# Will this change to a Trainium2 kernel pass its check?

The kernel runs 3 model parts in a row (switch, bloom560, glmedge) on the 8 cores of one Trainium2 chip. It is written with Tile and Bass and kept as a source tree under src/, which a build step joins into one file. The check builds it, runs it in the instruction-level simulator with the race detector on, and compares the outputs with a reference. The source before the change passes.

## The change

~~~diff
--- a/src/bloom560/sections.py
+++ b/src/bloom560/sections.py
@@ -32,11 +32,11 @@
         biases = prepare.biases(k)
         warm(k, 3, 14)
         rest(k, "z2t")
-        load.load_up(k, (6,))
+        load.load_up(k, (5, 6))
         k.dve.wait(k.nc.sync, biases)
         load.load_up(k, (2, 7))
         load.load_row_biases(k)
-        load.load_down(k, range(4))
+        load.load_down(k, range(3))
         attention.attention(k, biases)
 def feed(k):
     nc = k.nc
@@ -49,7 +49,7 @@
         gain = glm_load.load_gain(k)
         touch(k, pe="wo2 wu2_0 wu2_3 wu2_6 wu2_2 wu2_7 wd2_0 wd2_1", act="hid2", dve="z3 h3t")
         rest(k, "mix2")
-        late = load.load_down(k, range(4, 8))
+        late = load.load_down(k, range(3, 8))
         outproj.begin(k)
         warm(k, 2, 4)
         ticks = outproj.project(k)
@@ -60,8 +60,6 @@
         finished(k, k.dve, "own3")
         gelu = mlp.up(k, ready)
         finished(k, k.pe, *(f"wu2_{i}" for i in range(8)))
-        k.pe.wait(nc.sync, k.pe.n)
-        glm_load.load_down(k)
         nc.scalar.preload_act_table_set(LN_EXP)
         fold = glm_mlp.Fold(k, loaded)
         fold.multiply("gate")
--- a/src/common/stream.py
+++ b/src/common/stream.py
@@ -20,5 +20,5 @@
     for sem, count in tickets:
         engine.wait_ge(sem, count)
 def rest(k, name):
-    k.stream.load(getattr(k.a, name), k.a.first_column(name)[0:1, :], k.ins["bloom560_b_o"][0:1].unsqueeze(0))
+    k.stream.load(getattr(k.a, name), k.a.first_column(name)[1:2, :], k.ins["bloom560_b_o"][0:1].unsqueeze(0))
 
--- a/src/glmedge/load.py
+++ b/src/glmedge/load.py
@@ -8,7 +8,6 @@
         got[name] = [st.load(tile, tile[:, h, :, :], w[h, :, :, :]) for h in range(2)]
     return got
 def load_down(k):
-    w = k.ins["glmedge_w_down"][:, :].rearrange("(k p) f -> p k f", p=128)
-    for i in range(0, 6, 2):
-        k.stream.load(k.a.wd3, k.a.wd3[:, i : i + 2, :], w[:, i : i + 2, :])
+    w = k.ins["glmedge_w_down"][:, :].rearrange("(k p) (h f) -> h p k f", p=128, h=2)
+    return [k.stream.load(k.a.wd3, k.a.wd3[:, :, 1024 * h : 1024 * h + 1024], w[h, :, :, :]) for h in range(2)]
 
--- a/src/glmedge/mlp.py
+++ b/src/glmedge/mlp.py
@@ -60,9 +60,11 @@
     a = k.a
     for n in range(4):
         k.nc.tensor.matmul(a.bank(BANKS[n]), a.own3[0:32, :], a.y1b[0:32, 512 * (n % 2) : 512 * (n % 2) + 512], start=True, stop=False)
-def down(k, hid):
+def down(k, hid, got):
     nc, a, pe = k.nc, k.a, k.pe
     for n in range(4):
+        if n % 2 == 0:
+            landed(nc.tensor, got[n // 2])
         for m in range(FT):
             k.dve.wait(nc.tensor, hid[m // 4])
             last = nc.tensor.matmul(a.bank(BANKS[n]), a.hid3[:, m, :], a.wd3[:, m, 512 * n : 512 * n + 512], start=False, stop=m == FT - 1)
--- a/src/glmedge/sections.py
+++ b/src/glmedge/sections.py
@@ -1,7 +1,7 @@
 from src.common.order import finished, section
 from src.common.stream import rest
 from src.common.warm import touch, warm
-from src.glmedge import mlp
+from src.glmedge import load, mlp
 def feed(k):
     with section(
         k, "glm_mlp",
@@ -11,12 +11,14 @@
     ):
         k.nc.scalar.preload_act_table_set("silu_and_others")
         touched = touch(k, pe="w3g own3 y1b", act="x4 gate3", dve="part3_0", spare=4)
+        rest(k, "z4")
+        got = load.load_down(k)
         mlp.residual(k)
         warm(k, 3, 5)
         turned = mlp.turn(k)
         k.pe.wait(k.nc.sync, k.pe.n)
         warm(k, 3, 3)
-        mlp.down(k, mlp.gate_up(k, turned, touched))
+        mlp.down(k, mlp.gate_up(k, turned, touched), got)
 def finish(k):
     with section(k, "glm_sum", pe="ps same16 parts3_0 parts3_1 zeros", act="ps zeros y2_1", dve="ps y2_1"):
         touch(k, pe="same16", dve="y2_0", spare=4)
--- a/src/schedule.py
+++ b/src/schedule.py
@@ -25,10 +25,11 @@
         exchange(k, [(a.got2[:], a.mix2[:])], rearrange=HEADS)
         y0.send()
         bloom.feed(k)
+        on_rank0(k, y0.store)
         exchange(k, [(a.x4n[:], a.z4[1:32:2, :])], repeat="R j f -> S (R j) f")
         y1.send()
         glm.feed(k)
-        on_rank0(k, lambda: (y0.store(), y1.own()))
+        on_rank0(k, y1.own)
         exchange(k, [(a.parts3_0[:], a.part3_0[:]), (a.parts3_1[:], a.part3_1[:])], rearrange="R (S j) f -> S (R j) f", sizes=dict(j=16))
         glm.finish(k)
         y2.own()
--- a/src/switch/sections.py
+++ b/src/switch/sections.py
@@ -129,7 +129,7 @@
         rest(k, "sent")
         got_down = load.load_expert(k, "down")
         bloom_load.load_out_projection(k)
-        bloom_load.load_up(k, (3, 4, 5))
+        bloom_load.load_up(k, (3, 4))
         ready = experts.compaction(k)
         aside = prepare.alongside(k)
         hid = experts.gate_up(k, ready, aside)
~~~

## Review

The change moves weight loads between sections, alters rest, and moves y0.store; src/bloom560/sections.py holds several of the changed hunks. In which order do its sections issue rest, the up and down loads, and the glm_load.load_down that the change removes?

~~~text
$ cat -n src/bloom560/sections.py | sed -n '1,76p'
1	from src.bloom560 import attention, front, load, mlp, outproj, prepare
2	from src.common.kernel import ACTF
3	from src.common.norm import LN_EXP
4	from src.common.order import finished, section
5	from src.common.stream import rest
6	from src.common.warm import touch, warm
7	from src.glmedge import front as glm_front
8	from src.glmedge import load as glm_load
9	from src.glmedge import mlp as glm_mlp
10	from src.switch import combine
11	def begin(k):
12	    with section(
13	        k, "bloom_norm",
14	        pe="ps comb back_in ident z2 zeros",
15	        act="ps zeros y0b mv2 z2t",
16	        dve="ps y0b st2 mv2 z2",
17	    ):
18	        touch(k, pe="comb", act="z2t", dve="y0b z2")
19	        k.act.wait(k.nc.scalar, k.act(k.nc.scalar.activation(k.a.y0b[:, 767:768], k.a.zeros[:, 0:1], ACTF.Copy)))
20	        front.norm(k, *combine.combine(k))
21	        finished(k, k.dve, "z2t")
22	def attend(k):
23	    with section(
24	        k, "bloom_attention",
25	        pe="ps ident vrows wraw2 ba2 wext2 bx2 wqkv2 zall2_0 zall2_1 vt2 qa2 qb2 k2 p2 pt2 v2 nat2 zeros",
26	        act="ps zeros bias2 qa2 vt2 v2 s2 negm2 p2 pt2 mix2",
27	        dve="ps cols bias2 qa2 qb2 k2 v2 alibi2 negm2 s2 pt2 rec2 nat2 mix2",
28	        pool="strip3",
29	    ):
30	        glm_front.constants(k)
31	        touch(k, pe="wqkv2", act="qa2 vt2 v2 p2", dve="k2 qb2 s2 mix2")
32	        biases = prepare.biases(k)
33	        warm(k, 3, 14)
34	        rest(k, "z2t")
35	        load.load_up(k, (6,))
36	        k.dve.wait(k.nc.sync, biases)
37	        load.load_up(k, (2, 7))
38	        load.load_row_biases(k)
39	        load.load_down(k, range(4))
40	        attention.attention(k, biases)
41	def feed(k):
42	    nc = k.nc
43	    with section(
44	        k, "bloom_mlp",
45	        pe="ps zeros ones brow2 ident y0b got2 wo2 z3 h3t hid2 y1b " + " ".join(f"wd2_{i}" for i in range(8)),
46	        act="ps zeros mv2 shift2 z3 h3t gm2f bm2f hid2 cols r3 gate3",
47	        dve="g3 g3f w3u",
48	    ):
49	        gain = glm_load.load_gain(k)
50	        touch(k, pe="wo2 wu2_0 wu2_3 wu2_6 wu2_2 wu2_7 wd2_0 wd2_1", act="hid2", dve="z3 h3t")
51	        rest(k, "mix2")
52	        late = load.load_down(k, range(4, 8))
53	        outproj.begin(k)
54	        warm(k, 2, 4)
55	        ticks = outproj.project(k)
56	        k.pe.wait(nc.sync, ticks[-1])
57	        loaded = glm_load.load_gate_up(k) | {"g": gain}
58	        ready = outproj.norm(k, ticks)
59	        glm_front.own_rows(k)
60	        finished(k, k.dve, "own3")
61	        gelu = mlp.up(k, ready)
62	        finished(k, k.pe, *(f"wu2_{i}" for i in range(8)))
63	        k.pe.wait(nc.sync, k.pe.n)
64	        glm_load.load_down(k)
65	        nc.scalar.preload_act_table_set(LN_EXP)
66	        fold = glm_mlp.Fold(k, loaded)
67	        fold.multiply("gate")
68	        finished(k, k.act, "w3g")
69	        fold.multiply("up")
70	        finished(k, k.act, "g3f", "w3u")
71	        fold.add("gate", range(8))
72	        done = mlp.down(k, gelu, late)
73	        warm(k, 3, 10)
74	        glm_front.scale(k, glm_front.round_rows(k, done, lambda: fold.add("up", range(4))))
75	        finished(k, k.dve, *"ps st2 mv2 shift2 z3 h3t gm2f bm2f junk3 r3 strip3 w3g z4".split())
76	        fold.add("up", range(4, 8))
~~~

bloom_mlp loads wd3 after the wait at line 63 on k.pe.n, which follows the release of wu2_0 to wu2_7 at line 62; attend loads up parts at 35 and 37 and down parts at 39. How are SBUF addresses for these tiles set in src/bloom560/plan.py?

~~~text
$ cat -n src/bloom560/plan.py | sed -n '1,23p'
1	from src.common.arena import A0, BF, F32, W0, WD2, WO2, WQ2, WU2, stack
2	PLAN = {
3	    **{f"wd2_{c}": (WD2 + 8192 * c, [4, 1024], BF) for c in range(8)},
4	    **{f"wu2_{c}": (WU2 + 8192 * c, [4096], BF) for c in range(8)},
5	    **stack(WO2, ("wo2", [8, 1024], BF)),
6	    **stack(WQ2, ("wraw2", [3, 6, 128], BF), ("wqkv2", [6, 3, 128], BF), end=A0),
7	    **stack(WU2 + 16_384, ("wext2", [3, 6, 128], BF), end=WU2 + 21_504),
8	    **stack(W0 + 40_960, ("s2", [2, 1024], F32), ("p2", [2, 1024], BF), ("pt2", [2, 1024], BF), end=W0 + 57_344),
9	    **stack(W0 + 57_344, ("alibi2", [2, 1024], F32), end=WU2),
10	    **stack(
11	        A0,
12	        ("y0b", [768], BF), ("z2", [768], BF), ("z2t", [2, 6, 64], BF), ("qa2", [1024], BF), ("qb2", [1024], BF), ("k2", [1024], BF),
13	        ("vt2", [1024], BF), ("v2", [8, 2, 65], BF), ("nat2", [4, 64], BF), end=A0 + 22_016,
14	    ),
15	    **stack(A0 + 22_016, ("zall2_0", [8, 6, 64], BF), ("zall2_1", [8, 6, 64], BF), ("mix2", [8, 128], BF), ("got2", [8, 128], BF)),
16	    **stack(A0 + 22_016, ("hid2", [32, 128], BF), ("h3t", [8, 128], BF), ("z3", [1024], BF)),
17	    **stack(A0 + 38_944, ("y1b", [1024], BF), ("brow2", [2, 1024], BF), end=A0 + 45_088),
18	    **stack(
19	        A0 + 47_136,
20	        ("slope2", [2], BF), ("ga2", [6], BF), ("ba2", [6], BF), ("gx2", [6], BF), ("bx2", [6], BF), ("ga2f", [6], F32), ("gx2f", [6], F32),
21	        ("gm2", [8], BF), ("bm2", [8], BF), ("gm2f", [8], F32), ("bm2f", [8], F32), ("negm2", [16], F32), ("rec2", [8], F32), ("bias2", [4], F32), ("st2", [4, 6], F32), ("mv2", [2], F32), ("shift2", [1], F32), end=A0 + 48_160,
22	    ),
23	}
~~~

Which tiles does src/glmedge/plan.py place, and does it give wd3 or z4 fixed offsets?

~~~text
$ cat -n src/glmedge/plan.py | sed -n '1,16p'
1	from src.common.arena import A0, BF, F32, WO2, WU2, stack
2	PLAN = {
3	    **stack(WO2, ("w3g", [2, 8, 768], BF), ("w3u", [2, 8, 768], BF), end=A0 + 22_016),
4	    **stack(WU2, ("wd3", [6, 2048], BF)),
5	    **stack(A0 + 22_016, ("part3_0", [1024], BF), ("part3_1", [1024], BF), ("parts3_0", [1024], BF), ("parts3_1", [1024], BF)),
6	    **stack(A0 + 22_016, ("z4", [1024], BF)),
7	    **stack(WU2 + 24_576, ("y2all_0", [1024], BF), ("y2all_1", [1024], BF), ("y2_0", [1024], BF), ("y2_1", [1024], BF)),
8	    **stack(A0 + 30_208, ("hid3", [6, 128], BF), ("gate3", [768], F32), ("x4", [8, 128], BF), ("junk3", [512], BF), end=A0 + 38_400),
9	    **stack(A0 + 45_088, ("x4n", [1024], BF)),
10	    **stack(
11	        A0 + 38_400,
12	        ("own3", [128], BF), ("r3", [2], F32), ("g3", [2, 8], BF), ("g3f", [2, 8], F32),
13	        end=A0 + 38_944,
14	    ),
15	    **stack(A0 + 48_160, ("strip3", [240], BF)),
16	}
~~~

Lines 3 to 6 of src/glmedge/plan.py put wd3 at WU2 with 6 rows of 2048 BF16, over wu2_0 to wu2_2, and z4 at A0+22016, on top of part3_0. What does the changed rest do in src/common/stream.py, and what does load return and wait on?

~~~text
$ cat -n src/common/stream.py | sed -n '1,23p'
1	RING = 16
2	class Stream:
3	    def __init__(self, tc):
4	        self.queue = tc.nc.sync
5	        self.ring = [tc.alloc_semaphore(f"load{i}") for i in range(RING)]
6	        self.next, self.counts, self.done = 0, [0] * RING, {}
7	    def reset(self):
8	        self.counts, self.done = [0] * RING, {}
9	    def load(self, tensor, out, in_):
10	        i = self.next
11	        self.next = (i + 1) % RING
12	        sem = self.ring[i]
13	        if self.counts[i]:
14	            self.queue.wait_ge(sem, self.counts[i])
15	        self.queue.dma_start(out=out, in_=in_).then_inc(sem, 16)
16	        self.counts[i] += 16
17	        self.done.setdefault((sem, self.counts[i]), []).append(tensor[:])
18	        return sem, self.counts[i]
19	def landed(engine, *tickets):
20	    for sem, count in tickets:
21	        engine.wait_ge(sem, count)
22	def rest(k, name):
23	    k.stream.load(getattr(k.a, name), k.a.first_column(name)[0:1, :], k.ins["bloom560_b_o"][0:1].unsqueeze(0))
~~~

The two plans placed z4, part3_0 and hid2 all at A0+22016. How does src/common/arena.py define WU2, A0, first_column and the tiles?

~~~text
$ cat -n src/common/arena.py | sed -n '1,40p'
1	from concourse import mybir
2	BF, F32, I32 = mybir.dt.bfloat16, mybir.dt.float32, mybir.dt.int32
3	SIZE = {BF: 2, F32: 4, I32: 4}
4	BYTES = 210_944
5	W0 = 0
6	WD2, WU2, WO2, WQ2 = 0, 65_536, 131_072, 147_456
7	A0 = 158_208
8	C0 = 206_848
9	def nbytes(free, dtype):
10	    n = SIZE[dtype]
11	    for x in free:
12	        n *= x
13	    return n
14	class Arena:
15	    def __init__(self, tc, *plans):
16	        nc = tc.nc
17	        nc.alloc_sbuf_tensor("arena", [128, BYTES], mybir.dt.uint8)
18	        base = nc.sbuf_base - BYTES
19	        self.plan = {}
20	        for plan in plans:
21	            for name, (offset, free, dtype) in plan.items():
22	                assert name not in self.plan and offset % 32 == 0 and offset + nbytes(free, dtype) <= BYTES, name
23	                self.plan[name] = (offset, free, dtype)
24	                setattr(self, name, nc.alloc_sbuf_tensor_at(name, [128, *free], dtype, offset=base + offset))
25	        self.ps = nc.alloc_psum_tensor("ps", [128, 4096], F32)
26	    def first_column(self, name):
27	        column = getattr(self, name)[:]
28	        while len(column.shape) > 2:
29	            column = column[:, 0]
30	        return column[:, 0:1]
31	    def bank(self, b, n=1, dtype=F32):
32	        view = self.ps[:, 512 * b : 512 * (b + n)]
33	        return view if dtype == F32 else view.bitcast(dtype)
34	def stack(base, *items, end=BYTES):
35	    plan, at = {}, base
36	    for name, free, dtype in items:
37	        plan[name] = (at, free, dtype)
38	        at += -(-nbytes(free, dtype) // 32) * 32
39	    assert at <= end, (items[-1][0], at, end)
40	    return plan
~~~

The sections use section, finished, touch and rest as ordering tools. What does src/common/order.py emit for section and finished?

~~~text
$ cat -n src/common/order.py | sed -n '1,32p'
1	from contextlib import contextmanager
2	class Counter:
3	    def __init__(self, tc, name, engine):
4	        self.sem, self.engine, self.n = tc.alloc_semaphore(name), engine, 0
5	        self.seen = {}
6	    def __call__(self, ins, by=1):
7	        ins.then_inc(self.sem, by)
8	        self.n += by
9	        return self.n
10	    def wait(self, engine, tick):
11	        if tick > self.seen.get(engine, 0):
12	            engine.wait_ge(self.sem, tick)
13	            self.seen[engine] = tick
14	    def reset(self):
15	        self.n, self.seen = 0, {}
16	def finished(k, counter, *names):
17	    k.early.setdefault((counter.sem, counter.n), []).extend(getattr(k.a, x)[:] for x in names)
18	@contextmanager
19	def section(k, name, **uses):
20	    counters = dict(pe=k.pe, act=k.act, dve=k.dve, pool=k.pool)
21	    for c in counters.values():
22	        c.reset()
23	    k.stream.reset()
24	    k.early, done = {}, {}
25	    with k.tc.tile_critical(name=name, done=done):
26	        yield
27	        for which, names in uses.items():
28	            c = counters[which]
29	            assert c.n, (name, which)
30	            done.setdefault((c.sem, c.n), []).extend(getattr(k.a, x)[:] for x in names.split())
31	        for key, tensors in (*k.early.items(), *k.stream.done.items()):
32	            done.setdefault(key, []).extend(tensors)
~~~

The down function in src/glmedge/mlp.py now waits on landed with got. Is landed imported there, and what do Fold, turn and gate_up wait on?

~~~text
$ cat -n src/glmedge/mlp.py | sed -n '1,80p'
1	from src.common.arena import BF
2	from src.common.kernel import ACTF, ALU
3	from src.common.order import finished
4	from src.common.stream import landed
5	from src.glmedge.config import FT, KT
6	BANKS = (0, 1, 2, 7)
7	class Fold:
8	    def __init__(self, k, loaded):
9	        self.k, self.loaded, self.ticks = k, loaded, {}
10	        landed(k.nc.vector, *loaded["g"])
11	        self.gain = k.dve(k.nc.vector.tensor_copy(k.a.g3f[:], k.a.g3[:]))
12	    def multiply(self, name):
13	        k, s = self.k, self.k.nc.scalar
14	        k.dve.wait(s, self.gain)
15	        landed(s, self.loaded[name][0])
16	        w = k.a.w3g if name == "gate" else k.a.w3u
17	        self.ticks[name] = [k.act(s.activation(w[:, 0, t, :], w[:, 0, t, :], ACTF.Copy, scale=k.a.g3f[:, 0, t : t + 1])) for t in range(KT)]
18	    def add(self, name, tiles):
19	        k, v = self.k, self.k.nc.vector
20	        if 0 in tiles:
21	            landed(v, self.loaded[name][1])
22	        w = k.a.w3g if name == "gate" else k.a.w3u
23	        for t in tiles:
24	            k.act.wait(v, self.ticks[name][t])
25	            last = v.scalar_tensor_tensor(w[:, 0, t, :], w[:, 1, t, :], k.a.g3f[:, 1, t : t + 1], w[:, 0, t, :], op0=ALU.mult, op1=ALU.add)
26	        k.dve(last)
27	def turn(k):
28	    nc, a, act = k.nc, k.a, k.act
29	    ticks = []
30	    for half, bank in enumerate((5, 6)):
31	        out = a.bank(bank, dtype=BF)[:, 0:512]
32	        for t in range(4):
33	            last = nc.tensor.transpose(out[:, 128 * t : 128 * t + 128], a.x4n[:, 4 * half + t :: KT], a.ident[:])
34	        k.pe.wait(nc.scalar, k.pe(last))
35	        ticks.append(act(nc.scalar.copy(a.x4[:, 4 * half : 4 * half + 4, :], out.rearrange("p (k r) -> p k r", k=4))))
36	    return ticks
37	def gate_up(k, turned, touched):
38	    nc, a, pe, v, s, dve, act = k.nc, k.a, k.pe, k.nc.vector, k.nc.scalar, k.dve, k.act
39	    hid = a.hid3[:].rearrange("p m t -> p (m t)")
40	    ticks = []
41	    for i, w in enumerate((a.w3g, a.w3u)):
42	        for first, n in ((0, 4), (4, 2)):
43	            if first:
44	                k.dve.wait(nc.tensor, touched)
45	            for m in range(first, first + n):
46	                out = a.bank(3 + 2 * i + first // 4)[:, 128 * (m % 4) : 128 * (m % 4) + 128]
47	                for t in range(KT):
48	                    act.wait(nc.tensor, turned[i or t // 4])
49	                    last = nc.tensor.matmul(out, w[:, 0, t, 128 * m : 128 * m + 128], a.x4[:, t, :], start=t == 0, stop=t == KT - 1)
50	            tick = pe(last)
51	            pe.wait(v if i else s, tick)
52	            lo, hi = 128 * first, 128 * (first + n)
53	            if i == 0:
54	                gate = act(s.activation(a.gate3[:, lo:hi], a.bank(3 + first // 4)[:, 0 : hi - lo], ACTF.Silu))
55	            else:
56	                act.wait(v, gate)
57	                ticks.append(dve(v.tensor_tensor(hid[:, lo:hi], a.gate3[:, lo:hi], a.bank(5 + first // 4)[:, 0 : hi - lo], op=ALU.mult)))
58	    return ticks
59	def residual(k):
60	    a = k.a
61	    for n in range(4):
62	        k.nc.tensor.matmul(a.bank(BANKS[n]), a.own3[0:32, :], a.y1b[0:32, 512 * (n % 2) : 512 * (n % 2) + 512], start=True, stop=False)
63	def down(k, hid):
64	    nc, a, pe = k.nc, k.a, k.pe
65	    for n in range(4):
66	        for m in range(FT):
67	            k.dve.wait(nc.tensor, hid[m // 4])
68	            last = nc.tensor.matmul(a.bank(BANKS[n]), a.hid3[:, m, :], a.wd3[:, m, 512 * n : 512 * n + 512], start=False, stop=m == FT - 1)
69	        eng, c, copy = (nc.scalar, k.act, nc.scalar.copy) if n % 2 else (nc.vector, k.dve, nc.vector.tensor_copy)
70	        pe.wait(eng, pe(last))
71	        c(copy((a.part3_1 if n // 2 else a.part3_0)[:, 512 * (n % 2) : 512 * (n % 2) + 512], a.bank(BANKS[n])))
72	        if n == 1:
73	            finished(k, k.act, "part3_0")
74	            finished(k, k.dve, "part3_0")
75	def add_up(k, half):
76	    nc, a, pe = k.nc, k.a, k.pe
77	    parts, y2 = ((a.parts3_0, a.y2_0), (a.parts3_1, a.y2_1))[half]
78	    for n in range(2):
79	        cols, out = slice(512 * n, 512 * n + 512), a.bank(BANKS[2 * half + n])[0:16, :]
80	        tick = pe(nc.tensor.matmul(out, a.same16[:], parts[:, cols], start=True, stop=True))
~~~

Line 4 of src/glmedge/mlp.py imports landed; line 71 writes part3_0 whole, over z4's bytes, while rest drops the ticket that load returns for z4, so no wait in glm_mlp names it. Which partitions and columns does touch write in src/common/warm.py, and what does spare do?

~~~text
$ cat -n src/common/warm.py | sed -n '1,16p'
1	from src.common.kernel import ACTF
2	def warm(k, bank, n):
3	    out = k.a.bank(bank) if isinstance(bank, int) else bank
4	    for _ in range(n):
5	        k.nc.tensor.matmul(out, k.a.zeros[:, 0:128], k.a.zeros[:], start=True, stop=True)
6	def touch(k, pe="", act="", dve="", bank=7, spare=6):
7	    nc, column = k.nc, k.a.first_column
8	    for name in pe.split():
9	        nc.tensor.matmul(k.a.bank(bank)[0:1, 0:1], column(name), k.a.zeros[:, 0:1], start=True, stop=True)
10	    for names, eng, c, row in ((act, nc.scalar, k.act, 0), (dve, nc.vector, k.dve, 32)):
11	        cells = [column(name) for name in names.split()] + [k.a.bank(spare)[row : row + 1, 0:1]]
12	        for cell in cells:
13	            rows = slice(0, 128) if cell.shape[0] == 128 else slice(row, row + 1)
14	            last = eng.activation(cell, k.a.zeros[rows, 0:1], ACTF.Copy) if eng is nc.scalar else eng.memset(cell, 0.0)
15	        c.wait(eng, c(last))
16	    return k.dve.n
~~~

The source showed hazards: the z4 rest against the part3_0 writes at the same bytes, wd3 over wu2_0 to wu2_2 without line 63's wait, and wu2_5 and wd2_3 loaded later. Where do the docs define tile_critical and its entry waits?

~~~text
$ grep -rnE tile_critical docs
(library or docs, not printed)
~~~

Line 11 of src/common/warm.py takes a tile's first column, with all 128 partitions, as the cell, and line 14 memsets that whole cell on DVE, so the DVE touch of part3_0 covers partition 1. docs/trainium-docs/programming-models/02-tile.md lines 118 to 140 treat critical sections. What waits does Tile place at entry with done?

~~~text
$ cat -n docs/trainium-docs/programming-models/02-tile.md | sed -n '112,175p'
(library or docs, not printed)
~~~

The page states that Tile adds no waits between the instructions of a tile_critical body; the z4 rest and the touch memset of part3_0 share one body, and no wait seen so far orders them. Does src/bloom560/mlp.py pair late tickets with wd2_3 correctly?

~~~text
$ cat -n src/bloom560/mlp.py | sed -n '1,35p'
1	from src.bloom560.config import FT, KT
2	from src.bloom560.outproj import HALVES, row_bias
3	from src.common.columns import turned
4	from src.common.kernel import ACTF
5	def up(k, ready):
6	    nc, a, pe, act, s = k.nc, k.a, k.pe, k.act, k.nc.scalar
7	    ticks = []
8	    for g in range(FT // 4):
9	        bank = a.bank(3 + g % 4)
10	        if g >= 4:
11	            act.wait(nc.tensor, ticks[g - 4])
12	        for m in range(4 * g, 4 * g + 4):
13	            for t in range(KT):
14	                if g == 0:
15	                    ready[t][0].wait(nc.tensor, ready[t][1])
16	                w = getattr(a, f"wu2_{t}")
17	                last = nc.tensor.matmul(bank[:, 128 * (m % 4) : 128 * (m % 4) + 128], w[:, 128 * m : 128 * m + 128], a.h3t[:, t, :], start=t == 0, stop=t == KT - 1)
18	        pe.wait(s, pe(last))
19	        for m in range(4 * g, 4 * g + 4):
20	            last = s.activation(a.hid2[:, m, :], bank[:, 128 * (m % 4) : 128 * (m % 4) + 128], ACTF.Gelu_apprx_tanh, bias=turned(a, "bloom560_b_up", m))
21	        ticks.append(act(last))
22	    return ticks
23	def down(k, ticks, late):
24	    nc, a = k.nc, k.a
25	    done = []
26	    for lo, hi in HALVES:
27	        row_bias(k, 1, lo)
28	        for m in range(FT):
29	            k.act.wait(nc.tensor, ticks[m // 4])
30	            if lo == 0 and m % 4 == 0 and m // 4 in late:
31	                nc.tensor.wait_ge(*late[m // 4])
32	            w = getattr(a, f"wd2_{m // 4}")
33	            last = nc.tensor.matmul(a.ps[:, lo:hi], a.hid2[:, m, :], w[:, m % 4, lo:hi], start=False, stop=m == FT - 1, skip_group_check=True)
34	        done.append(k.pe(last))
35	    return done
~~~

late now holds five tickets, for range(3, 8). What does load_down in src/bloom560/load.py return, in how many transfers, and what does load_up read for part 5?

~~~text
$ cat -n src/bloom560/load.py | sed -n '1,36p'
1	from src.common import columns
2	from src.common.kernel import src
3	def load_qkv(k, zeros):
4	    st, a, ins = k.stream, k.a, k.ins
5	    k.pool.wait(k.nc.sync, zeros)
6	    for i, name in enumerate("qkv"):
7	        w = ins[f"bloom560_w_{name}"]
8	        st.load(a.wraw2, a.wraw2[:, i, :, :], w[0:768, :].rearrange("(p k) c -> p k c", p=128))
9	        st.load(a.wext2, a.wext2[0:42, i, :, :], w[768:1020, :].rearrange("(p k) c -> p k c", p=42))
10	        st.load(a.wext2, a.wext2[42:43, i, 0:4, :], w[1020:1024, :].rearrange("(p k) c -> p k c", p=1))
11	    for ext, name in ((a.gx2, "bloom560_g_a"), (a.bx2, "bloom560_b_a")):
12	        columns.direct(k, ext, name, 6, first=768, rows=42)
13	        st.load(ext, ext[42:43, 0:4], ins[name][1020:1024].rearrange("(p k) -> p k", p=1))
14	def load_vectors(k):
15	    st, a, ins = k.stream, k.a, k.ins
16	    for tile, name in ((a.ga2, "bloom560_g_a"), (a.ba2, "bloom560_b_a")):
17	        columns.direct(k, tile, name, 6)
18	    for tile, name in ((a.gm2, "bloom560_g_m"), (a.bm2, "bloom560_b_m")):
19	        columns.direct(k, tile, name, 8)
20	    st.load(a.slope2, a.slope2[:], src(ins["bloom560_slope"], 0, (0, 128), (1, 2)))
21	def load_out_projection(k):
22	    w = k.ins["bloom560_w_o"][:, :].rearrange("(k p) c -> p k c", p=128)
23	    for i in range(0, 8, 4):
24	        k.stream.load(k.a.wo2, k.a.wo2[:, i : i + 4, :], w[:, i : i + 4, :])
25	def load_up(k, chunks):
26	    w = k.ins["bloom560_w_up"][:, :].rearrange("(p k) f -> p k f", p=128)
27	    for c in chunks:
28	        tile = getattr(k.a, f"wu2_{c}")
29	        k.stream.load(tile, tile[:], w[:, c, :])
30	def load_down(k, chunks):
31	    w = k.ins["bloom560_w_down"][:, :].rearrange("(c k p) f -> c p k f", p=128, k=4)
32	    tiles = {c: getattr(k.a, f"wd2_{c}") for c in chunks}
33	    return {c: k.stream.load(tile, tile[:], w[c, :, :, :]) for c, tile in tiles.items()}
34	def load_row_biases(k):
35	    for i, name in enumerate(("b_o", "b_down")):
36	        k.stream.load(k.a.brow2, k.a.brow2[0:1, i, :], k.ins[f"bloom560_{name}"][:].unsqueeze(0))
~~~

warm.py lines 11 and 14 make the DVE touch cover partition 1 of part3_0, the bytes of the new z4 rest. Does the check report this pair as a race?

## Verdict

1. The change moves the wd3 load from bloom_mlp into glm_mlp, after a new rest of z4. It also loads wu2_5 and wd2_3 later, moves rest to partition 1 and stores y0 earlier.
2. wd3: src/glmedge/plan.py line 4 puts it over wu2_0 to wu2_2. Line 62 of src/bloom560/sections.py lists these under the PE count, so Tile orders the load at the section edge; down waits on got. Closed.
3. wd2_3: load_down returns a dict by chunk, and src/bloom560/mlp.py lines 30 and 31 wait on it. wu2_5 starts at 65536 + 8192 * 5 = 106496; its load is listed in stream.done, so Tile orders the later PE reads. Closed.
4. z4 and part3_0 both start at A0 + 22016 (src/glmedge/plan.py lines 5 and 6). Before, no SP write touched those bytes inside glm_mlp. Now rest writes partition 1, column 0, by DMA, while touch (warm.py lines 11 to 14) memsets part3_0's column on all 128 rows, and mlp.py line 71 copies over it. Tile adds no waits between the instructions of one body. Nothing in glm_mlp takes the rest's ticket. The SP write and DVE memset are unordered both ways. This weighs most and fires: a data race.

Forecast: data race.

## The check

~~~text
tile_stack_switch_bloom560_glmedge.py: 40 modules, 1745 lines
E   concourse.bass_interp.WorkerRaceCondition: Worker process crashed during simulation: 2 (exit code 1), 4 (exit code 1), 6 (exit code 1)
E   Worker 2 raised bass_rust.RaceCondition: Single-core race (core 1)
E   WRITE(timed_kernel/z4_242) without proper synchronization with prior op WRITE(timed_kernel/part3_0_238) which is DVE instruction #260, but this WRITE is only synchronized with DVE instructions through #255. The current op is SDMA packets on HWDGE queue of SP (qSPDynamicHW) engines 0 (#83 on engine 0).
E   Prior Instruction I-3521 : DVE Memset wait:S[DMAHOSTGEN3_88]>=32 out=[dt.bfloat16@timed_kernel/part3_0_238_set:[[1024, 128], [1, 1]]] mode=Const constant=0  layer=timed_kernel
E   Current Instruction I-3524 :  SP DMACopy wait:S[DMAHOSTGEN3_88]>=32 out=[dt.bfloat16@timed_kernel/z4_242_set+1024:[[1024, 1], [1, 1]]] in=[dt.bfloat16@bloom560_b_o_set:[[1, 1], [1, 1]]] queue=qSPDynamicHW mode=Copy oob_is_err=True cce_op=AluOpType.bypass single_packet=False ant_dge_precooked=True  update:S[load2]+=16 layer=timed_kernel
E   Prior WRITE AP: PhysicalAccessPattern(ap=[[1024, 128], [1, 1]], offset=0, dtype=dt.bfloat16, dynamic_ap_info=None, memref='timed_kernel/part3_0_238', memsetref='timed_kernel/part3_0_238_set', shape_register=None, bass_ap=None)
E   Current WRITE AP: PhysicalAccessPattern(ap=[[1024, 1], [1, 1]], offset=1024, dtype=dt.bfloat16, dynamic_ap_info=None, memref='timed_kernel/z4_242', memsetref='timed_kernel/z4_242_set', shape_register=None, bass_ap=None)
E   Shadow view of prior WRITE:1288
E   Shadow view of current WRITE:1802
E   Prior Instruction Traceback:
E     File "test_sim_stack_switch_bloom560_glmedge.py", line 1161, in test_tile_stack_switch_bloom560_glmedge
E       _rtest()
E     File "test_sim_stack_switch_bloom560_glmedge.py", line 867, in test_tile_stack_switch_bloom560_glmedge
E       _ret = tile_stack_switch_bloom560_glmedge_kernel(tc, ins, outs)
E     File "src/main.py:29, in tile_stack_switch_bloom560_glmedge_kernel
E       schedule__run(k)
E     File "src/schedule.py:31, in schedule__run
E       glmedge_sections__feed(k)
E     File "src/glmedge/sections.py:13, in glmedge_sections__feed
E       touched = common_warm__touch(k, pe="w3g own3 y1b", act="x4 gate3", dve="part3_0", spare=4)
E     File "src/common/warm.py:14, in common_warm__touch
E       last = eng.activation(cell, k.a.zeros[rows, 0:1], common_kernel__ACTF.Copy) if eng is nc.scalar else eng.memset(cell, 0.0)
E   Current Instruction Traceback:
E     File "test_sim_stack_switch_bloom560_glmedge.py", line 1161, in test_tile_stack_switch_bloom560_glmedge
E       _rtest()
E     File "test_sim_stack_switch_bloom560_glmedge.py", line 867, in test_tile_stack_switch_bloom560_glmedge
E       _ret = tile_stack_switch_bloom560_glmedge_kernel(tc, ins, outs)
E     File "src/main.py:29, in tile_stack_switch_bloom560_glmedge_kernel
E       schedule__run(k)
E     File "src/schedule.py:31, in schedule__run
E       glmedge_sections__feed(k)
E     File "src/glmedge/sections.py:14, in glmedge_sections__feed
E       common_stream__rest(k, "z4")
E     File "src/common/stream.py:23, in common_stream__rest
E       k.stream.load(getattr(k.a, name), k.a.first_column(name)[1:2, :], k.ins["bloom560_b_o"][0:1].unsqueeze(0))
E     File "src/common/stream.py:15, in load
E       self.queue.dma_start(out=out, in_=in_).then_inc(sem, 16)
E   caused by RuntimeError: in instruction I-3524: OpDebugInfo(OpDebugInfoData { op_name: None, tensorizer_id: None, filename: Some("tile_stack_switch_bloom560_glmedge.py"), lineno: Some(92), bass_funcname: Some("common_stream__Stream.load"), kernel_name: Some("test_tile_stack_switch_bloom560_glmedge:timed_kernel"), 
E   (The other workers' errors are in this exception's `raised`, and on stderr.)
1 failed
~~~

## Finding the cause

The check confirmed the pair: the SP write of z4 is unordered with the DVE memset of part3_0, and both print the same wait, DMAHOSTGEN3_88 >= 32. Can SP be held by the touch's own tick in place of a write to z4, so that the wd3 loads still start behind the z4 sends?

The message names DVE Memset I-3521 on part3_0 (touch, src/glmedge/sections.py line 13, through src/common/warm.py line 14) and SP DMACopy I-3524 on z4 (the new rest, line 14). src/glmedge/plan.py lines 5 and 6 place both tiles at A0 + 22016. The memset covers 128 rows of the first column; the DMA writes row 1 of it. Both wait for DMAHOSTGEN3_88 >= 32 but not for each other, since both stand in the body of glm_mlp and Tile adds no waits between the instructions of one body. Line 14, added by the change, set it off. The memset already carries the wait that rest was likely added to give SP, so SP can wait for the DVE tick that touch puts on its last memset, behind this one.

~~~diff
--- a/src/glmedge/sections.py
+++ b/src/glmedge/sections.py
@@ -11,7 +11,7 @@
     ):
         k.nc.scalar.preload_act_table_set("silu_and_others")
         touched = touch(k, pe="w3g own3 y1b", act="x4 gate3", dve="part3_0", spare=4)
-        rest(k, "z4")
+        k.dve.wait(k.nc.sync, touched)
         got = load.load_down(k)
         mlp.residual(k)
         warm(k, 3, 5)
~~~

The check likely passes: SP no longer writes z4's bytes in glm_mlp, and the two wd3 loads start after the DVE touch, which itself waits for DMAHOSTGEN3_88. The earlier y0.store on rank 0 is the remaining unproved point, likely harmless.

~~~text
tile_stack_switch_bloom560_glmedge.py: 40 modules, 1745 lines
Relative error of output 0 in the simulator: 4.140e-03
Relative error of output 1 in the simulator: 6.874e-03
Relative error of output 2 in the simulator: 7.983e-03
1 passed
~~~

## Why

In src/glmedge/sections.py the change put rest of z4 behind touch in the body of glm_mlp. src/glmedge/plan.py starts z4 and part3_0 both at A0 + 22_016. The DVE memset of touch covers part3_0's first column in 128 rows; the SP DMA wrote row 1 of it. By docs/trainium-docs/programming-models/02-tile.md, Tile inserts no waits among the instructions inside a tile_critical body. The check raised RaceCondition on that pair: the memset is DVE instruction #260, and the DMA was synchronized with DVE only through #255. With the rest replaced by an SP wait for touch's DVE tick, the check passed; that run does not isolate whether the wait is needed.

In these runs, glm_mlp failed with an SP DMA into z4 unordered with the DVE memset of part3_0's same bytes, and held without that DMA.

Read before the verdict: src/bloom560/sections.py:1-76, src/bloom560/plan.py:1-23, src/glmedge/plan.py:1-16, src/common/stream.py:1-23, src/common/arena.py:1-40, src/common/order.py:1-32, src/glmedge/mlp.py:1-80, src/common/warm.py:1-16, docs/trainium-docs/programming-models/02-tile.md:112-175, src/bloom560/mlp.py:1-35, src/bloom560/load.py:1-36.
